# Will this change to a Trainium2 kernel pass its check?

The kernel runs 3 model parts in a row (w2v, aftf, olmo1) on the 8 cores of one Trainium2 chip. It is written with Tile and Bass and kept as a source tree under src/, which a build step joins into one file. The check builds it, runs it in the instruction-level simulator with the race detector on, and compares the outputs with a reference. The source before the change passes.

## The change

~~~diff
--- a/src/aftf/load.py
+++ b/src/aftf/load.py
@@ -14,11 +14,9 @@
 def positions(K):
     return [blocked(K, "pos", "aftf_pos")]
 def early(K):
-    return [
-        *(folded(K, f"w{n}2", "aftf_w_" + n) for n in "kvq"),
-        folded(K, "wup2", "aftf_w_mup"),
-        blocked(K, "wdn2", "aftf_w_mdown"),
-    ]
+    return [folded(K, f"w{n}2", "aftf_w_" + n) for n in "kvq"]
+def mlp(K):
+    return [folded(K, "wup2", "aftf_w_mup"), blocked(K, "wdn2", "aftf_w_mdown")]
 def late(K):
     return [blocked(K, "wo2", "aftf_w_o")]
 
--- a/src/common/mlp.py
+++ b/src/common/mlp.py
@@ -28,7 +28,7 @@
             s.last(s.act, hid, a[p.vec], a.pair[3])
             banks.give(s.act.tick(nc.scalar.activation(out=out, in_=ps, func=ACTF.Gelu_apprx_tanh, bias=b)))
             yield
-def down(K, s, p, banks, tiles):
+def down(K, s, p, banks, tiles, dve=True):
     nc, a, T = K.nc, K.A, p.T
     w, hid = a[p.wdn], a[p.hid]
     s.pe.wait(*banks.emptied[-1:])
@@ -37,18 +37,18 @@
             ps = banks.take(nr * T)
             for k in range(4):
                 mm = nc.tensor.matmul(ps, lhsT=w[:, k, 128 * j : 128 * j + 128], rhs=hid[:, k, r0 * T : r0 * T + nr * T], start=k == 0, stop=k == 3)
-            e, copy = ((s.dve, nc.vector.tensor_copy), (s.act, nc.scalar.copy))[banks.i % 2]
+            e, copy = (s.dve, nc.vector.tensor_copy) if dve and banks.i % 2 == 0 else (s.act, nc.scalar.copy)
             e.wait(s.pe.tick(mm))
             out = a[f"{p.ps}{j // 4}"]
             s.last(s.pe, w, hid)
             s.last(e, out, a.pair[3])
             banks.give(e.tick(copy(out[:, r0 : r0 + nr, T * (j % 4) : T * (j % 4) + T], ps.rearrange("p (s t) -> p s t", t=T))))
             yield
-def run(K, p, ups=(), downs=(), loads=()):
+def run(K, p, ups=(), downs=(), loads=(), dve=True):
     a = K.A
     with section(K, f"mlp_{p.hid}_{len(ups)}{len(downs)}") as s:
         banks = Banks(K, s)
-        for steps in (up(K, s, p, banks, ups), down(K, s, p, banks, downs)):
+        for steps in (up(K, s, p, banks, ups), down(K, s, p, banks, downs, dve)):
             for _ in steps:
                 if banks.i == 1:
                     K.stream.put(K, s, loads, (s.pe, 1))
--- a/src/common/warm.py
+++ b/src/common/warm.py
@@ -1,9 +1,11 @@
 from src.common.section import section
+def matmuls(K, ps, n):
+    ident = K.A["ident"]
+    for _ in range(n):
+        step = K.nc.tensor.matmul(ps, lhsT=ident[:, :], rhs=ident[:, :].unsqueeze(1).broadcast_to([128, 4, 128]), start=True, stop=True)
+    return step
 def run(K, n):
     with section(K, "warm") as s:
-        ident = K.A["ident"]
-        for _ in range(n):
-            step = K.nc.tensor.matmul(K.A.bank(7)[:, 0:128], lhsT=ident[:, :], rhs=ident[:, :], start=True, stop=True)
-        s.pe.tick(step)
-        s.last(s.pe, ident, K.A.pair[3])
+        s.pe.tick(matmuls(K, K.A.bank(7), n))
+        s.last(s.pe, K.A["ident"], K.A.pair[3])
 
--- a/src/schedule.py
+++ b/src/schedule.py
@@ -28,39 +28,38 @@
     load_(K, "first", load.first(K))
     load.entered(K)
     consts.make(K)
+    load_(K, "late_rows", load.late_rows(K))
     K.read_rank()
     load_(K, "kept", load.kept(K) + load.after(K))
     with exchange.round_of(K, 6, "h0_1", "mixA_d", "mixB_d", "hA_d", "pA_d0", "pA_d1"):
         w2v_enter.run(K)
         gather(K, "h0_1", "h0_s")
-        load.late_columns(K)
-        both = attend.Attend(K, (w2v.A, w2v.B))
-        attend.steps(K, both, 12, qkv.Rest(K, load.second(K)))
+        both, dense = attend.Attend(K, (w2v.A, w2v.B)), qkv.Dense(K)
+        attend.steps(K, both, 12, qkv.Rest(K, load.project(K)))
         scatter(K, "mixA_d", "mixA_s")
-        attend.steps(K, both, 5, kept=attend.FLIPS)
-        project.matmuls(K, A, olmo1_load.vectors(K) + olmo1_load.gate_up(K, "up00", "up01"))
+        attend.steps(K, both, 5, dense, kept=attend.FLIPS)
+        project.matmuls(K, A, load.up(K) + olmo1_load.vectors(K) + olmo1_load.gate_up(K, "up00"))
         project.statistics(K, A)
         project.norm(K, A)
         project.columns(K, A)
         gather(K, "hA_d", "hA_s")
         project.bias(K, A)
         olmo1_load.cast(K)
-        attend.steps(K, both, 7)
+        attend.steps(K, both, 7, dense)
         scatter(K, "mixB_d", "mixB_s")
         tables.load(K, ACTF.Gelu_apprx_tanh)
+        mlp.run(K, A, range(4), loads=load.down(K) + olmo1_load.gate_up(K, "up01", "gate00") + aftf_load.positions(K))
         fold = olmo1_fold.Fold(K, 0)
         olmo1_fold.steps(K, fold, 8)
-        mlp.run(K, A, range(4), loads=load.third(K) + olmo1_load.gate_up(K, "gate00", "gate01") + aftf_load.positions(K) + aftf_load.early(K) + aftf_load.vectors(K))
-        mlp.run(K, A, downs=range(4))
+        mlp.run(K, A, downs=range(4), dve=False)
         scatter(K, "pA_d0", "pA_s0")
-        mlp.run(K, A, downs=range(4, 8))
+        mlp.run(K, A, downs=range(4, 8), dve=False)
         pA = scatter(K, "pA_d1", "pA_s1", later=True)
         project.matmuls(K, B)
         project.statistics(K, B)
         pA()
-        aftf_load.cast(K)
     with exchange.round_of(K, 5, "x1_d", "hB_d", "mix2_d", "h2_d0", "h2_d1"):
-        finish.run(K, A, ("stg2", 0), olmo1_load.gate_up(K, "up11"))
+        finish.run(K, A, ("stg2", 0), olmo1_load.gate_up(K, "gate01") + aftf_load.early(K) + aftf_load.vectors(K))
         enter.run(K, a["yA"])
         project.columns(K, aftf_groups.ENTER)
         x1 = gather(K, "x1_d", "x1_s", later=True)
@@ -73,11 +72,12 @@
         near.flip(K)
         olmo1_fold.steps(K, fold, 4)
         warm.run(K, 20)
-        mix.run(K, aftf_load.late(K))
+        aftf_load.cast(K)
+        mix.run(K, aftf_load.late(K) + aftf_load.mlp(K))
         scatter(K, "mix2_d", "mix2_s")
         olmo1_fold.steps(K, fold)
         mlp.run(K, B, (0, 1))
-        project.matmuls(K, P, olmo1_load.gate_up(K, "up10", "gate10"))
+        project.matmuls(K, P, olmo1_load.gate_up(K, "up10", "up11", "gate10"))
         project.statistics(K, P)
         project.norm(K, P)
         mlp.run(K, B, (2,))
--- a/src/w2v/attend.py
+++ b/src/w2v/attend.py
@@ -26,9 +26,11 @@
         if 0 <= i - 4 < n:
             self.copied.append(copy(K, s, self.todo[i - 4], i - 4, *self.flipped[i - 4]))
         if rest:
-            rest.step(s, i)
+            rest.go(s, i, 0)
         if i < n:
             self.exps.append(weigh(K, s, self.todo[i], i, self.exps[-2:-1], [m for m, _ in self.flipped[i - 4 : i - 3]]))
+        if rest:
+            rest.go(s, i, 1)
         if 0 <= i - 3 < n:
             self.flipped.append(flip(K, s, i - 3, FLIPS[(i - 3) % 2], self.scaled[i - 3], self.copied[-2:-1]))
         if 0 <= i - 1 < n:
--- a/src/w2v/enter.py
+++ b/src/w2v/enter.py
@@ -1,42 +1,44 @@
-from src.common import norms, vectors
+from src.common import norms, vectors, warm
 from src.common.section import section
 from src.common.types import ACTF, ALU
 from src.w2v import qkv
 from src.w2v.config import D, EPS
-from src.w2v.load import BA, EARLY_COLUMNS, GA
+from src.w2v.load import BA, EARLY_COLUMNS, GA, LATE_COLUMNS
 ROWS, X = 80, 5
 GROUPS = ((0, 1), (2, 3), (4,))
 def run(K):
     nc, a, st = K.nc, K.A, K.A["st1"]
     with section(K, "enter_w2v") as s:
-        columns = s.pe.tick(vectors.flip(K, a.bank(7)[:, 0:18], a["rows0"], EARLY_COLUMNS))
+        early, late = a.bank(7)[:, 0:18], a.bank(7)[:, 32:53]
+        vectors.flip(K, early, a["rows0"], EARLY_COLUMNS)
+        columns = s.pe.tick(vectors.flip(K, late, a["rows1"], LATE_COLUMNS))
+        warm.matmuls(K, a.bank(6), 9)
         sums = [sums_of(K, s, t) for t in (3, 4)]
         for t in (0, 1):
             ready = norms.stats(s, nc, a[f"xt{t}"], st[:, t, :])
         for t in (0, 1):
             ready = norms.mean_var(s, nc, st[:, t, :], ready)
-        ready = {0: norms.rstd(s, nc, st[:, 0:2, :], EPS, a["power"][:, 0:2], ready)}
-        two = norms.mean_var(s, nc, st[:, 2, :], norms.stats(s, nc, a["xt2"], st[:, 2, :]))
-        norms.moments(s, nc, st[:, 3, :], D, sums[0])
-        ready[1] = norms.rstd(s, nc, st[:, 2:4, :], EPS, a["power"][:, 0:2], (s.dve, s.dve.n))
-        flipped = [flip(K, s, t, normalize(K, s, t, ready[0])) for t in (0, 1)]
+        first = norms.rstd(s, nc, st[:, 0:2, :], EPS, a["power"][:, 0:2], ready)
+        norms.mean_var(s, nc, st[:, 2, :], norms.stats(s, nc, a["xt2"], st[:, 2, :]))
+        flipped = [flip(K, s, t, normalize(K, s, t, first)) for t in (0, 1)]
         s.dve.wait(columns)
-        s.act.wait(s.dve.tick(nc.vector.tensor_copy(a["vec0"][:, :], a.bank(7)[:, 0:18])))
+        nc.vector.tensor_copy(a["vec1"][:, 0:21], late)
+        s.act.wait(s.dve.tick(nc.vector.tensor_copy(a["vec0"][:, :], early)))
         sc = st[0:ROWS, X, :]
         rows = norms.stats(s, nc, a["xe1"], sc)
         rows = norms.rstd(s, nc, sc, EPS, a["power"][0:ROWS, 0:1], norms.mean_var(s, nc, sc, rows))
         done = {0: emptied(K, s, 0, flipped[-1])}
-        ready[2] = norms.rstd(s, nc, st[:, 4:5, :], EPS, a["power"][:, 0:1], norms.moments(s, nc, st[:, 4, :], D, sums[1]))
-        keys, asked = keys_of(K, s, 0, done[0]), queries_of(K, s, 0)
-        taken = biased(K, s, 0, keys)
+        second = norms.rstd(s, nc, st[:, 2:4, :], EPS, a["power"][:, 0:2], norms.moments(s, nc, st[:, 3, :], D, sums[0]))
         s.dve.wait(rows)
         x = s.dve.tick(norms.normalize(nc, a["xe1"][:, :], a["xe1"][:, :], sc))
+        third = norms.rstd(s, nc, st[:, 4:5, :], EPS, a["power"][:, 0:1], norms.moments(s, nc, st[:, 4, :], D, sums[1]))
+        keys = keys_of(K, s, 0, done[0])
         sent = row_columns(K, s, x)
-        flipped = [flip(K, s, t, normalize(K, s, t, ready[1])) for t in (2, 3)]
+        taken, asked = biased(K, s, 0, keys), queries_of(K, s, 0)
+        flipped = [flip(K, s, t, normalize(K, s, t, second)) for t in (2, 3)]
         stored = [values_of(K, s, t, 6, sent[0]) for t in (0, 1)]
-        last = normalize(K, s, 4, ready[2])
+        last, asked = normalize(K, s, 4, third), asking(K, s, 0, asked)
         done[1] = emptied(K, s, 1, flipped[-1])
-        asked = asking(K, s, 0, asked)
         stored = qkv.valued(K, s, s.act, 0, 2, a.bank(6)[:, 0:256], stored[-1])
         flipped = flip(K, s, 4, last, *done[0])
         keys, more = keys_of(K, s, 1, [taken, *done[1]]), queries_of(K, s, 1, asked)
@@ -48,10 +50,11 @@
         biased(K, s, 2, keys)
         asking(K, s, 2, more)
         qkv.valued(K, s, s.dve, 4, 1, a.bank(6)[:, 0:128], values_of(K, s, 4, 6, stored))
-        s.last(s.pe, a["rows0"], a["ones"], a["ident"], a["xe1"], a["h0_0"], *(a[f"w{n}1"] for n in "qkv"), *(a[f"xt{t}"] for t in range(5)))
+        s.last(s.pe, a["rows0"], a["rows1"], a["ones"], a["ident"], a["xe1"], a["h0_0"], *(a[f"w{n}1"] for n in "qkv"), *(a[f"xt{t}"] for t in range(5)))
         s.last(s.pool, st, a["power"])
         for e in (s.act, s.dve):
             s.last(e, a["h0_0"], a["vec0"], st, *a.pair)
+        s.last(s.dve, a["vec1"])
         s.last(s.act, a["sq"], a["xt3"], a["xt4"])
 def sums_of(K, s, t):
     x, junk, sc = K.A[f"xt{t}"], K.A["sq"][:, 2 * (t % 2) : 2 * (t % 2) + 2, :], K.A["st1"][:, t, :]
--- a/src/w2v/load.py
+++ b/src/w2v/load.py
@@ -1,6 +1,5 @@
 from concourse import bass
 from src.common import vectors
-from src.common.section import section
 from src.common.stream import blocked, folded
 from src.w2v.config import A, B, rows
 GA, BA, BQ, BK = 0, 8, 16, 17
@@ -14,17 +13,14 @@
     t = [(xt[t], xt[t][:, :], x[128 * t : 128 * t + 128, :]) for t in range(5)]
     v = {n: vectors.row(K, "rows0", "w2v_" + n, c) for n, c in EARLY.items()}
     w = {n: folded(K, f"w{n}1", "w2v_w_" + n) for n in "kqv"}
-    return [*t[0:2], v["g_a"], v["b_a"], v["b_k"], v["b_q"], *t[2:4], w["k"], w["q"], w["v"], t[4]]
+    return [*t[0:4], v["g_a"], v["b_a"], v["b_k"], v["b_q"], t[4], w["k"], w["q"], w["v"]]
 def entered(K):
     nc, x, xe = K.nc, K.ins["w2v_x"], K.A["xe1"]
     rank = nc.scalar.partition_id()
     nc.scalar.dma_start(out=xe[0:64, :], in_=x[bass.ds(rank * 64 + 640, 64), :])
     nc.scalar.dma_start(out=xe[64:80, :], in_=x[bass.ds(rank * 16 + 1152, 16), :])
-    for n, c in LATE.items():
-        _, dst, src = vectors.row(K, "rows1", "w2v_" + n, c)
-        nc.scalar.dma_start(out=dst, in_=src)
-    _, dst, src = vectors.row(K, "bo1", "w2v_b_o", 0)
-    nc.scalar.dma_start(out=dst, in_=src)
+def late_rows(K):
+    return [vectors.row(K, "rows1", "w2v_" + n, c) for n, c in LATE.items()] + [vectors.row(K, "bo1", "w2v_b_o", 0)]
 def kept(K):
     out = []
     for g in (A, B):
@@ -34,15 +30,10 @@
     return out
 def after(K):
     return [(K.A["bd1"], K.A["bd1"][:, :], K.ins["w2v_b_down"][:].unsqueeze(0).broadcast_to([96, 1024]))]
-def second(K):
-    return [blocked(K, "wo1", "w2v_w_o"), folded(K, "wup1", "w2v_w_up")]
-def third(K):
+def project(K):
+    return [blocked(K, "wo1", "w2v_w_o")]
+def up(K):
+    return [folded(K, "wup1", "w2v_w_up")]
+def down(K):
     return [blocked(K, "wdn1", "w2v_w_down")]
-def late_columns(K):
-    with section(K, "vectors_w2v") as s:
-        ps = K.A.bank(7)[:, 0:21]
-        s.dve.wait(s.pe.tick(vectors.flip(K, ps, K.A["rows1"], LATE_COLUMNS)))
-        s.dve.tick(K.nc.vector.tensor_copy(K.A["vec1"][:, 0:21], ps))
-        s.last(s.pe, K.A["rows1"], K.A["ones"])
-        s.last(s.dve, K.A["vec1"], K.A.pair[3])
 
--- a/src/w2v/qkv.py
+++ b/src/w2v/qkv.py
@@ -1,3 +1,4 @@
+from src.common import warm
 from src.common.types import ACTF, ALU
 from src.w2v.config import BLOCK
 from src.w2v.load import BK, BQ
@@ -27,55 +28,78 @@
 def parity(cols, odd):
     return cols.rearrange("p (i two) -> p i two", two=2)[:, :, odd]
 class Rest:
-    STEPS = {3: "keys", 4: "more", 5: "values", 6: "queries_b0", 7: "more_values", 8: "flip_values", 9: "queries_b1"}
+    CHUNKS = {2: (1, 1), 3: (2, 1), 4: (1, 0), 5: (1, 1), 6: (1, 1), 7: (1, 1), 8: (1, 1), 9: (1, 1), 10: (1, 1)}
     def __init__(self, K, loads):
-        self.K, self.h0, self.h1, self.marks, self.loads = K, K.A["h0_0"], K.A["h0_1"], [], loads
-    def step(self, s, i):
-        s.pe.wait(*self.marks)
-        if i in self.STEPS:
-            self.s = s
-            self.marks.append(getattr(self, self.STEPS[i])(self.K.A.bank(7)))
+        self.K, self.h0, self.h1, self.marks, self.loads, self.ps = K, K.A["h0_0"], K.A["h0_1"], [], loads, K.A.bank(7)
+        self.pieces = self.all()
+    def go(self, s, i, place):
+        self.s = s
+        if not place:
+            s.pe.wait(*self.marks)
+        n = self.CHUNKS.get(i, (0, 0))[place]
+        for _ in range(n):
+            next(self.pieces)
+        if n:
             s.last(s.pe, self.h0, self.h1, *(self.K.A[f"w{n}1"] for n in "qkv"))
-            s.last(self.marks[-1][0], self.K.A.pair[3])
-    def project(self, ps, w, cols):
-        return self.s.pe.tick(features(self.K, ps, w, cols))
-    def keys(self, ps):
-        full = self.project(ps, "wk1", lambda k: self.h1[:, :, 80 * k : 80 * k + 64])
-        self.K.stream.put(self.K, self.s, self.loads, full)
-        return biased(self.K, self.s, BLOCK, 512, ps, full)
-    def more(self, ps):
-        K, s, kT, b = self.K, self.s, self.K.A["kT"], self.K.A["vec0"][:, BK : BK + 1]
-        self.project(ps[:, 0:128], "wk1", lambda k: self.h1[:, :, 80 * k + 64 : 80 * k + 80])
-        full = self.project(ps[:, 128:320], "wq1", lambda k: self.some(k, 1))
-        s.dve.wait(full)
+            s.last(s.act, self.K.A.pair[3])
+            s.last(s.dve, self.K.A.pair[3])
+    def project(self, ps, w, cols, by):
+        self.s.pe.wait(*self.marks)
+        for k in range(8):
+            step = self.K.nc.tensor.matmul(ps, lhsT=self.K.A[w][:, k, :], rhs=cols(k), start=k == 0, stop=k == 7)
+            if k < 7 and k % by == by - 1:
+                yield
+        self.full = self.s.pe.tick(step)
+    def all(self):
+        K, ps, h0, h1, kT, b = self.K, self.ps, self.h0, self.h1, self.K.A["kT"], self.K.A["vec0"][:, BK : BK + 1]
+        first, rest = (lambda k: h1[:, :, 80 * k : 80 * k + 64]), (lambda k: h1[:, :, 80 * k + 64 : 80 * k + 80])
+        yield from self.project(ps, "wk1", first, 2)
+        K.stream.put(K, self.s, self.loads, self.full)
+        self.marks.append(biased(K, self.s, BLOCK, 512, ps, self.full))
+        yield
+        yield from self.project(ps[:, 0:128], "wk1", rest, 8)
+        yield
+        yield from self.project(ps[:, 128:320], "wq1", lambda k: self.some(k, 1), 8)
+        s = self.s
+        s.dve.wait(self.full)
         s.last(s.dve, kT)
         s.dve.tick(K.nc.vector.tensor_scalar(out=kT[:, BLOCK + 512 : BLOCK + 640], in0=ps[:, 0:128], scalar1=b, scalar2=None, op0=ALU.add))
-        return queries(K, s, "A", 320, 192, ps[:, 128:320], full)
+        self.marks.append(queries(K, s, "A", 320, 192, ps[:, 128:320], self.full))
+        yield
+        yield from self.project(ps[:, 0:320], "wq1", lambda k: parity(h0[:, k, :], 0), 3)
+        self.marks.append(queries(K, self.s, "B", 0, 320, ps[:, 0:320], self.full))
+        yield
+        yield from self.project(ps, "wv1", first, 2)
+        self.transposed(ps, 0, 512)
+        yield
+        yield from self.project(ps[:, 0:128], "wv1", rest, 8)
+        self.transposed(ps[:, 0:128], 512, 128)
+        yield
+        s, vT = self.s, K.A["vT"]
+        s.pe.wait(*self.marks)
+        for t in range(5):
+            step = K.nc.tensor.transpose(K.A.half(7)[:, 128 * t : 128 * t + 128], vT[:, 128 * t : 128 * t + 128], K.A["ident"][:, :])
+        s.last(s.pe, vT, K.A["ident"])
+        s.last(s.act, vT)
+        self.marks.append(valued(K, s, s.act, 5, 5, K.A.half(7)[:, 0:640], s.pe.tick(step)))
+        yield
+        yield from self.project(ps[:, 0:192], "wq1", lambda k: self.some(k, 0), 8)
+        yield
+        yield from self.project(ps[:, 192:320], "wq1", lambda k: h1[:, 6:8, 80 * k : 80 * k + 64], 8)
+        yield
+        yield from self.project(ps[:, 320:448], "wq1", rest, 8)
+        self.marks.append(queries(K, self.s, "B", 320, 448, ps[:, 0:448], self.full))
+        yield
     def some(self, k, odd):
         return self.h1[:, 0:6, 80 * k : 80 * k + 64].rearrange("p r (i two) -> p r i two", two=2)[:, :, :, odd]
-    def values(self, ps):
-        return self.transposed(ps, 0, 512, self.project(ps, "wv1", lambda k: self.h1[:, :, 80 * k : 80 * k + 64]))
-    def more_values(self, ps):
-        ps = ps[:, 0:128]
-        self.vT = self.transposed(ps, 512, 128, self.project(ps, "wv1", lambda k: self.h1[:, :, 80 * k + 64 : 80 * k + 80]))
-        return self.vT
-    def transposed(self, ps, c, n, full):
-        self.s.act.wait(full)
-        return self.s.act.tick(self.K.nc.scalar.copy(self.K.A["vT"][:, c : c + n], ps))
-    def flip_values(self, _):
-        K, ps = self.K, self.K.A.half(7)[:, 0:640]
-        self.s.pe.wait(self.vT)
-        for t in range(5):
-            step = K.nc.tensor.transpose(ps[:, 128 * t : 128 * t + 128], K.A["vT"][:, 128 * t : 128 * t + 128], K.A["ident"][:, :])
-        self.s.last(self.s.pe, K.A["vT"], K.A["ident"])
-        self.s.last(self.s.act, K.A["vT"])
-        return valued(K, self.s, self.s.act, 5, 5, ps, self.s.pe.tick(step))
-    def queries_b0(self, ps):
-        full = self.project(ps[:, 0:320], "wq1", lambda k: parity(self.h0[:, k, :], 0))
-        return queries(self.K, self.s, "B", 0, 320, ps[:, 0:320], full)
-    def queries_b1(self, ps):
-        self.project(ps[:, 0:192], "wq1", lambda k: self.some(k, 0))
-        self.project(ps[:, 192:320], "wq1", lambda k: self.h1[:, 6:8, 80 * k : 80 * k + 64])
-        full = self.project(ps[:, 320:448], "wq1", lambda k: self.h1[:, :, 80 * k + 64 : 80 * k + 80])
-        return queries(self.K, self.s, "B", 320, 448, ps[:, 0:448], full)
+    def transposed(self, ps, c, n):
+        self.s.act.wait(self.full)
+        self.marks.append(self.s.act.tick(self.K.nc.scalar.copy(self.K.A["vT"][:, c : c + n], ps)))
+class Dense:
+    def __init__(self, K):
+        self.K = K
+    def go(self, s, i, place):
+        if place:
+            warm.matmuls(self.K, self.K.A.bank(7), 1)
+            s.last(s.pe, self.K.A["ident"], self.K.A.pair[3])
 
~~~

## Review

The diff moves loads, adds dense warm matmuls and changes the section order in src/schedule.py. What order of sections, rounds and loads surrounds the moved calls in that file?

~~~text
$ cat -n src/schedule.py | sed -n '1,80p'
1	from src.aftf import enter, mix, near
2	from src.aftf import groups as aftf_groups
3	from src.aftf import load as aftf_load
4	from src.aftf import plan as aftf_plan
5	from src.common import arena, consts, exchange, finish, mlp, project, stores, tables, warm
6	from src.common.context import Kernel
7	from src.common.types import ACTF
8	from src.olmo1 import down, gateup
9	from src.olmo1 import enter as olmo1_enter
10	from src.olmo1 import fold as olmo1_fold
11	from src.olmo1 import load as olmo1_load
12	from src.olmo1 import plan as olmo1_plan
13	from src.w2v import attend, load, qkv
14	from src.w2v import enter as w2v_enter
15	from src.w2v import config as w2v
16	from src.w2v import plan as w2v_plan
17	from src.w2v.groups import GROUP
18	PLAN = {**consts.PLAN, **w2v_plan.PLAN, **aftf_plan.PLAN, **olmo1_plan.PLAN}
19	def run(tc, ins, outs):
20	    nc = tc.nc
21	    with nc.sbuf_tensor("arena", [128, arena.SIZE // 4], arena.F32) as slab:
22	        K = Kernel(tc, ins, outs, arena.Arena(nc, slab, PLAN))
23	        with tc.manual_schedule():
24	            stages(K)
25	def stages(K):
26	    a, load_ = K.A, K.stream.issue
27	    A, B, (C, D), P = GROUP["A"], GROUP["B"], aftf_groups.STRIPES, aftf_groups.PROJECT
28	    load_(K, "first", load.first(K))
29	    load.entered(K)
30	    consts.make(K)
31	    K.read_rank()
32	    load_(K, "kept", load.kept(K) + load.after(K))
33	    with exchange.round_of(K, 6, "h0_1", "mixA_d", "mixB_d", "hA_d", "pA_d0", "pA_d1"):
34	        w2v_enter.run(K)
35	        gather(K, "h0_1", "h0_s")
36	        load.late_columns(K)
37	        both = attend.Attend(K, (w2v.A, w2v.B))
38	        attend.steps(K, both, 12, qkv.Rest(K, load.second(K)))
39	        scatter(K, "mixA_d", "mixA_s")
40	        attend.steps(K, both, 5, kept=attend.FLIPS)
41	        project.matmuls(K, A, olmo1_load.vectors(K) + olmo1_load.gate_up(K, "up00", "up01"))
42	        project.statistics(K, A)
43	        project.norm(K, A)
44	        project.columns(K, A)
45	        gather(K, "hA_d", "hA_s")
46	        project.bias(K, A)
47	        olmo1_load.cast(K)
48	        attend.steps(K, both, 7)
49	        scatter(K, "mixB_d", "mixB_s")
50	        tables.load(K, ACTF.Gelu_apprx_tanh)
51	        fold = olmo1_fold.Fold(K, 0)
52	        olmo1_fold.steps(K, fold, 8)
53	        mlp.run(K, A, range(4), loads=load.third(K) + olmo1_load.gate_up(K, "gate00", "gate01") + aftf_load.positions(K) + aftf_load.early(K) + aftf_load.vectors(K))
54	        mlp.run(K, A, downs=range(4))
55	        scatter(K, "pA_d0", "pA_s0")
56	        mlp.run(K, A, downs=range(4, 8))
57	        pA = scatter(K, "pA_d1", "pA_s1", later=True)
58	        project.matmuls(K, B)
59	        project.statistics(K, B)
60	        pA()
61	        aftf_load.cast(K)
62	    with exchange.round_of(K, 5, "x1_d", "hB_d", "mix2_d", "h2_d0", "h2_d1"):
63	        finish.run(K, A, ("stg2", 0), olmo1_load.gate_up(K, "up11"))
64	        enter.run(K, a["yA"])
65	        project.columns(K, aftf_groups.ENTER)
66	        x1 = gather(K, "x1_d", "x1_s", later=True)
67	        project.norm(K, B)
68	        project.columns(K, B)
69	        x1()
70	        gather(K, "hB_d", "hB_s")
71	        project.bias(K, B)
72	        near.weigh(K)
73	        near.flip(K)
74	        olmo1_fold.steps(K, fold, 4)
75	        warm.run(K, 20)
76	        mix.run(K, aftf_load.late(K))
77	        scatter(K, "mix2_d", "mix2_s")
78	        olmo1_fold.steps(K, fold)
79	        mlp.run(K, B, (0, 1))
80	        project.matmuls(K, P, olmo1_load.gate_up(K, "up10", "gate10"))
~~~

src/schedule.py lines 61 to 76 show that aftf_load.cast runs today before finish, enter and project.columns for aftf_groups.ENTER; the diff places it after warm. What does cast in src/aftf/load.py write, and which tiles do its vector rows fill?

~~~text
$ cat -n src/aftf/load.py | sed -n '1,50p'
1	from src.aftf.config import BA, BK, BM, BQ, BUP, BV, GA, GM
2	from src.common.stream import blocked, folded
3	def vectors(K):
4	    i, t, loads = K.ins, K.A["vec2_b"], []
5	    for name, c, n in (("g_a", GA, 8), ("b_a", BA, 8), ("b_q", BQ, 1), ("b_k", BK, 1), ("b_v", BV, 1), ("g_m", GM, 8), ("b_m", BM, 8)):
6	        loads.append((t, t[:, c : c + n], i["aftf_" + name][:].rearrange("(p k) -> p k", k=n)))
7	    loads.append((t, t[:, BUP : BUP + 4], i["aftf_b_mup"][:].rearrange("(j p) -> p j", p=128), "by elements"))
8	    loads.append((K.A["bkrow"], K.A["bkrow"][:, :], i["aftf_b_k"][:].unsqueeze(0)))
9	    for n, src in (("bo2", "b_o"), ("bd2", "b_mdown")):
10	        loads.append((K.A[n], K.A[n][:, :], i["aftf_" + src][:].unsqueeze(0).broadcast_to([64, 1024])))
11	    return loads
12	def cast(K):
13	    K.nc.gpsimd.tensor_copy(K.A["vec2"][:, 0:39], K.A["vec2_b"][:, 0:39])
14	def positions(K):
15	    return [blocked(K, "pos", "aftf_pos")]
16	def early(K):
17	    return [
18	        *(folded(K, f"w{n}2", "aftf_w_" + n) for n in "kvq"),
19	        folded(K, "wup2", "aftf_w_mup"),
20	        blocked(K, "wdn2", "aftf_w_mdown"),
21	    ]
22	def late(K):
23	    return [blocked(K, "wo2", "aftf_w_o")]
~~~

Lines 12 and 13 show that cast copies vec2_b into vec2 on gpsimd, outside any section, and lines 3 to 7 fill vec2_b. Hazard one: a reader of vec2 that now stands before cast. Which lines over src/ name vec2, vec2_b or ENTER?

~~~text
$ grep -rnE 'vec2|ENTER|\.vec\b|"vec|vec=' src
src/olmo1/plan.py:25:    "vec3": (197 * KB + 320, (128, 16), F32, 0, 15),
src/olmo1/plan.py:26:    "vec3_b": (197 * KB + 384, (128, 16), BF16, 0, 5),
src/olmo1/fold.py:17:        high, g, t = a[f"{w}{self.c}1"], a["vec3"], a[f"ft{self.c}{self.i % 3}"]
src/olmo1/fold.py:23:        low, g, t = a[f"{w}{self.c}0"], a["vec3"], a[f"ft{self.c}{(self.i - 1) % 3}"]
src/olmo1/load.py:2:    t = K.A["vec3_b"]
src/olmo1/load.py:5:    K.nc.gpsimd.tensor_copy(K.A["vec3"][:, :], K.A["vec3_b"][:, :])
src/schedule.py:65:        project.columns(K, aftf_groups.ENTER)
src/common/section.py:2:ENGINES = ("tensor", "scalar", "vector", "gpsimd")
src/common/mlp.py:26:            b, out = a[p.vec][:, p.bup + j : p.bup + j + 1], hid[:, j, r0 * T : r0 * T + nr * T]
src/common/mlp.py:28:            s.last(s.act, hid, a[p.vec], a.pair[3])
src/common/project.py:44:    z, h, vec = a[p.z], a[p.h], a[p.vec]
src/aftf/mix.py:30:    vec, m = a["vec2"], a["negmax"]
src/aftf/groups.py:3:ENTER = SimpleNamespace(T=MINE, at=0, z="zg2", h="x1_s", vec="vec2", gain=GA, bias=BA, banks=(4, 5))
src/aftf/groups.py:7:        T=32, at=32 * h, z="zg2", h=f"h2_s{h}", vec="vec2", gain=GM, bias=BM, banks=((4, 5), (0, 2))[h], hd=f"h2_d{h}", wup="wup2", hid=f"hid2_{h}", bup=BUP,
src/aftf/plan.py:32:    "vec2": (197 * KB + 160, (128, 40), F32, 0, 15),
src/aftf/plan.py:33:    "vec2_b": (198 * KB, (128, 40), BF16, 0, 7),
src/aftf/load.py:4:    i, t, loads = K.ins, K.A["vec2_b"], []
src/aftf/load.py:13:    K.nc.gpsimd.tensor_copy(K.A["vec2"][:, 0:39], K.A["vec2_b"][:, 0:39])
src/w2v/groups.py:7:        T=g.mine, mix=f"mix{n}_d", w="wo1", bias_row="bo1", halves=((0, 2), (6, 7))["AB".index(n)], xb=f"x{n}b", x="x" + n, z="zg", h=f"h{n}_s", scratch="stg1", row="AB".index(n), vec="vec1", gain=GM, bias=BM, eps=EPS,
src/w2v/plan.py:48:    "vec0": (198 * KB + 576, (128, 18), F32, 0, 2),
src/w2v/plan.py:49:    "vec1": (197 * KB, (128, 40), F32, 0, 13),
src/w2v/enter.py:24:        s.act.wait(s.dve.tick(nc.vector.tensor_copy(a["vec0"][:, :], a.bank(7)[:, 0:18])))
src/w2v/enter.py:54:            s.last(e, a["h0_0"], a["vec0"], st, *a.pair)
src/w2v/enter.py:79:    nc, vec = K.nc, K.A["vec0"]
src/w2v/attend.py:95:        step = nc.vector.tensor_scalar(out=dst, in0=src, scalar1=a["vec1"][:, BV : BV + 1], scalar2=None, op0=ALU.add)
src/w2v/attend.py:96:    s.last(s.dve, mixed, a["vec1"], a.pair[2])
src/w2v/load.py:42:    with section(K, "vectors_w2v") as s:
src/w2v/load.py:45:        s.dve.tick(K.nc.vector.tensor_copy(K.A["vec1"][:, 0:21], ps))
src/w2v/load.py:47:        s.last(s.dve, K.A["vec1"], K.A.pair[3])
src/w2v/qkv.py:14:    s.last(s.act, K.A["kT"], K.A["vec0"])
src/w2v/qkv.py:15:    bias = K.A["vec0"][:, BK : BK + 1]
src/w2v/qkv.py:18:    q, b = K.A["q" + g], K.A["vec0"][:, BQ : BQ + 1]
src/w2v/qkv.py:20:    s.last(s.dve, q, K.A["vec0"])
src/w2v/qkv.py:47:        K, s, kT, b = self.K, self.s, self.K.A["kT"], self.K.A["vec0"][:, BK : BK + 1]
~~~

The grep shows ENTER at src/aftf/groups.py line 3 with vec="vec2", cast in src/aftf/load.py line 13 as the one named writer, and src/common/project.py line 44 fetching a[p.vec]. Does project.columns really read those columns for this group, and with what waits?

~~~text
$ cat -n src/common/project.py | sed -n '1,75p'
1	from src.common import norms
2	from src.common.section import section
3	from src.common.types import ACTF, ALU
4	def matmuls(K, p, loads=()):
5	    nc, a, T = K.nc, K.A, p.T
6	    mix, w = a[p.mix], a[p.w]
7	    with section(K, "project_" + p.x) as s:
8	        for half, bank in enumerate(p.halves):
9	            ps, cols = a.bank(bank)[0:T, :], slice(512 * half, 512 * half + 512)
10	            if p.bias_row:
11	                nc.tensor.matmul(ps, lhsT=a["ones"][0:1, 0:T], rhs=a[p.bias_row][0:1, cols], start=True, stop=False)
12	                s.last(s.pe, a["ones"], a[p.bias_row])
13	            for r in range(8):
14	                mm = nc.tensor.matmul(ps, lhsT=mix[:, r, :], rhs=w[:, r, cols], start=r == 0 and not p.bias_row, stop=r == 7)
15	                if half == r == 0:
16	                    K.stream.put(K, s, loads, s.pe.tick(mm))
17	            s.free(s.pe.tick(mm), a.pair[bank // 2])
18	        s.last(s.pe, mix, w)
19	def statistics(K, p):
20	    nc, a, T = K.nc, K.A, p.T
21	    x, xb, sc = a[p.x], a[p.xb], a[p.scratch][0:T, p.row, :]
22	    with section(K, "stats_" + p.x) as s:
23	        for half, bank in enumerate(p.halves):
24	            ps, cols = a.bank(bank), slice(512 * half, 512 * half + 512)
25	            s.dve.wait(s.dve.tick(nc.vector.tensor_tensor(out=x[:, cols], in0=xb[:, cols], in1=ps[0:T, :], op=ALU.add)))
26	            s.last(s.dve, a.pair[bank // 2])
27	            ready = s.dve.tick(nc.vector.bn_stats(out=sc[:, 2 + 6 * half : 8 + 6 * half], in_=x[:, cols]))
28	        norms.rstd(s, nc, sc, p.eps, a["power"][0:T, 0:1], norms.mean_var(s, nc, sc, ready))
29	        s.last(s.dve, x, xb)
30	        s.last(s.pool, a["power"], a[p.scratch])
31	def norm(K, p):
32	    nc, a, T = K.nc, K.A, p.T
33	    x, z, sc = a[p.x], a[p.z], a[p.scratch][0:T, p.row, :]
34	    with section(K, "norm_" + p.x) as s:
35	        s.dve.tick(norms.normalize(nc, z[0:T, :], x[:, :], sc))
36	        s.last(s.dve, x, z, a[p.scratch])
37	def bias(K, p):
38	    x, after = K.A[p.x], K.A[p.after]
39	    with section(K, "bias_" + p.x) as s:
40	        s.pool.tick(K.nc.gpsimd.tensor_tensor(out=x[:, :], in0=x[:, :], in1=after[0 : p.T, :], op=ALU.add))
41	        s.last(s.pool, x, after)
42	def columns(K, p):
43	    nc, a, T = K.nc, K.A, p.T
44	    z, h, vec = a[p.z], a[p.h], a[p.vec]
45	    with section(K, "columns_" + p.h) as s:
46	        for half, clock in enumerate((s.dve, s.act)):
47	            ps, chunks = a.half(p.banks[half]), (range(5), range(5, 8))[half]
48	            for i, k in enumerate(chunks):
49	                x = z[p.at : p.at + T, :].rearrange("p (f k) -> p f k", k=8)[:, :, k]
50	                step = nc.tensor.transpose(ps[:, T * i : T * i + T], x, a["ident"][p.at : p.at + T, p.at : p.at + T])
51	            clock.wait(s.pe.tick(step))
52	            for i, k in enumerate(chunks):
53	                g, b = vec[:, p.gain + k : p.gain + k + 1], vec[:, p.bias + k : p.bias + k + 1]
54	                out, in_ = h[:, k, :], ps[:, T * i : T * i + T]
55	                if half:
56	                    step = nc.scalar.activation(out=out, in_=in_, func=ACTF.Identity, bias=b, scale=g)
57	                else:
58	                    step = nc.vector.tensor_scalar(out=out, in0=in_, scalar1=g, scalar2=b, op0=ALU.mult, op1=ALU.add)
59	            clock.tick(step)
60	            s.last(clock, h, vec, a.pair[p.banks[half] // 2])
61	        s.last(s.pe, z, a["ident"])
~~~

vec2 needs the meaning of its plan entry, since src/aftf/plan.py line 32 gives (197 * KB + 160, (128, 40), F32, 0, 15) and earlier tiles may hold the bytes. How does the arena make a tile and treat its predecessors?

~~~text
$ grep -rnE . src/common/arena.py
1:from src.common.types import BF16, F32
2:SIZE = 207 * 1024
3:PAIRS = 4
4:ROOT = {"y0_root": [1280, 1024], "y1_root0": [256, 1024], "y1_root1": [256, 1024], "y2_root0": [256, 1536], "y2_root1": [256, 512]}
5:def width(shape, dtype):
6:    n = 4 if dtype == F32 else 2
7:    for d in shape[1:]:
8:        n *= d
9:    return n
10:def check(plan):
11:    rows = [(o, o + width(s, t), a, b, n) for n, (o, s, t, a, b) in plan.items()]
12:    for i, (lo, hi, a, b, n) in enumerate(rows):
13:        assert hi <= SIZE and lo % 32 == 0, f"{n} ends at {hi}"
14:        for lo2, hi2, a2, b2, n2 in rows[:i]:
15:            assert hi <= lo2 or hi2 <= lo or b < a2 or b2 < a, f"{n} and {n2} share bytes in stages {max(a, a2)}..{min(b, b2)}"
16:class Arena:
17:    def __init__(self, nc, slab, plan):
18:        check(plan)
19:        base = nc.lookup_mloc(slab).addr
20:        self.t = {n: nc.alloc_sbuf_tensor_at(n, list(s), t, offset=base + o) for n, (o, s, t, _, _) in plan.items()}
21:        for name, shape in ROOT.items():
22:            self.t[name] = nc.dram_tensor(name, shape, BF16)
23:        self.pair = [nc.alloc_psum_tensor(f"pair{i}", [128, 2, 512], F32) for i in range(PAIRS)]
24:    def __getitem__(self, name):
25:        return self.t[name]
26:    def bank(self, i):
27:        return self.pair[i // 2][:, i % 2, :]
28:    def half(self, i):
29:        return self.pair[i // 2][:, i % 2, :].bitcast(BF16)
~~~

src/common/project.py lines 44 to 60 do read gain and bias columns of vec on scalar and vector, so for ENTER the reads of vec2 stand before the moved cast; src/common/arena.py lines 16 to 20 allocate at fixed offsets and write nothing. What orders a section's accesses against work outside it, in src/common/section.py, named by line 2 of project.py?

~~~text
$ cat -n src/common/section.py | sed -n '1,80p'
1	from contextlib import contextmanager
2	ENGINES = ("tensor", "scalar", "vector", "gpsimd")
3	def whole(t):
4	    return t[tuple(slice(None) for _ in t.shape)]
5	class Clock:
6	    def __init__(self, section, engine, sem):
7	        self.section, self.engine, self.sem, self.n, self.seen = section, engine, sem, 0, {}
8	    def tick(self, step):
9	        step.then_inc(self.sem, 1)
10	        self.n += 1
11	        return self, self.n
12	    def wait(self, *marks):
13	        for clock, n in marks:
14	            if clock.section is self.section and self.seen.get(clock, 0) < n:
15	                self.seen[clock] = n
16	                self.engine.wait_ge(clock.sem, n)
17	class Section:
18	    def __init__(self, nc, sems, done):
19	        self.done, self.at_end, self.loads = done, {}, {}
20	        self.sp = Clock(self, nc.sync, None)
21	        self.clocks = [Clock(self, getattr(nc, e), sem) for e, sem in zip(ENGINES, sems)]
22	        self.pe, self.act, self.dve, self.pool = self.clocks
23	    def free(self, mark, *tensors):
24	        self.done.setdefault((mark[0].sem, mark[1]), []).extend(map(whole, tensors))
25	    def last(self, clock, *tensors):
26	        for t in tensors:
27	            self.at_end[clock, t.name] = t
28	    def close(self):
29	        for (clock, _), t in self.at_end.items():
30	            self.free((clock, clock.n), t)
31	        for c in self.clocks:
32	            if c.n:
33	                self.done.setdefault((c.sem, c.n), [])
34	@contextmanager
35	def section(K, name):
36	    done = {}
37	    with K.nc.named_scope(name), K.tc.tile_critical(name=name, done=done):
38	        s = Section(K.nc, K.sems, done)
39	        yield s
40	        s.close()
~~~

The arena lines did not show how a read of unwritten bytes is reported. Do docs/ state what the simulator does with a read of SBUF that nothing has written?

~~~text
$ grep -rnE '[Uu]ninit|unwritten|never written|not been written|[Nn]a[Nn]' docs
(library or docs, not printed)
~~~

The entries of vec1, vec2 and vec3 are to be compared with what else lies at 197 KB. Which plan entries name offsets from 195 to 199 KB?

~~~text
$ grep -rnE '19[5-9] \* KB|pos"|"w[kvq]2"|"wup2"|"wdn2"|"yA"|"zg2"' src
src/olmo1/plan.py:25:    "vec3": (197 * KB + 320, (128, 16), F32, 0, 15),
src/olmo1/plan.py:26:    "vec3_b": (197 * KB + 384, (128, 16), BF16, 0, 5),
src/olmo1/enter.py:6:    sc, z, x = a["stg2"][0:32, 2, :], a["zg2"], y[0:32, :]
src/olmo1/enter.py:15:    z, z3 = a["zg2"], a["z3_s"]
src/schedule.py:64:        enter.run(K, a["yA"])
src/schedule.py:92:        stores.send_stripes(K, a["y0_root"], w2v.A.stripes, a["yA"])
src/aftf/mix.py:33:        k, full = project(K, s, 0, "wk2", a["bkrow"][:, :])
src/aftf/mix.py:39:        v, full = project(K, s, 1, "wv2")
src/aftf/mix.py:46:        q, full = project(K, s, 2, "wq2")
src/aftf/mix.py:57:        s.last(s.pe, a["x1_d"], a["wk2"], a["wv2"], a["wq2"], a["bkrow"], a["ones"], a["ident"], a["nearT"])
src/aftf/groups.py:3:ENTER = SimpleNamespace(T=MINE, at=0, z="zg2", h="x1_s", vec="vec2", gain=GA, bias=BA, banks=(4, 5))
src/aftf/groups.py:4:PROJECT = SimpleNamespace(T=MINE, mix="mix2_d", w="wo2", bias_row=None, halves=(0, 2), xb="xC", x="xC", z="zg2", scratch="stg2", row=1, eps=EPS, after="bd2")
src/aftf/groups.py:7:        T=32, at=32 * h, z="zg2", h=f"h2_s{h}", vec="vec2", gain=GM, bias=BM, banks=((4, 5), (0, 2))[h], hd=f"h2_d{h}", wup="wup2", hid=f"hid2_{h}", bup=BUP,
src/aftf/groups.py:8:        wdn="wdn2", ps=f"p2_{h}_s", pd=f"p2_{h}_d", x="xC", y="y2",
src/aftf/near.py:8:    pos, m = a["pos"], a["negmax"]
src/aftf/near.py:20:    pos, nearT = a["pos"], a["nearT"]
src/aftf/plan.py:4:    "pos": (42 * KB, (128, 4, 512), BF16, 0, 9),
src/aftf/plan.py:6:    "wq2": (22 * KB, (128, 8, 128), BF16, 5, 10),
src/aftf/plan.py:7:    "wk2": (24 * KB, (128, 8, 128), BF16, 5, 10),
src/aftf/plan.py:8:    "wv2": (20 * KB, (128, 8, 128), BF16, 5, 10),
src/aftf/plan.py:9:    "wup2": (26 * KB, (128, 8, 512), BF16, 5, 14),
src/aftf/plan.py:10:    "wdn2": (34 * KB, (128, 4, 1024), BF16, 5, 14),
src/aftf/plan.py:23:    "zg2": (205 * KB, (64, 1024), BF16, 8, 15),
src/aftf/plan.py:30:    "bo2": (199 * KB, (64, 1024), BF16, 5, 8),
src/aftf/plan.py:32:    "vec2": (197 * KB + 160, (128, 40), F32, 0, 15),
src/aftf/plan.py:33:    "vec2_b": (198 * KB, (128, 40), BF16, 0, 7),
src/aftf/plan.py:34:    "stg2": (197 * KB + 512, (128, 3, 16), F32, 4, 15),
src/aftf/plan.py:35:    "negmax": (198 * KB + 512, (128, 8), F32, 0, 10),
src/aftf/plan.py:36:    "bkrow": (198 * KB + 128, (1, 128), BF16, 0, 10),
src/aftf/enter.py:11:        s.dve.tick(norms.normalize(nc, a["zg2"][:, :], x[:, :], sc))
src/aftf/enter.py:13:        s.last(s.dve, x, a["zg2"], a["stg2"])
src/aftf/load.py:15:    return [blocked(K, "pos", "aftf_pos")]
src/aftf/load.py:19:        folded(K, "wup2", "aftf_w_mup"),
src/aftf/load.py:20:        blocked(K, "wdn2", "aftf_w_mdown"),
src/w2v/plan.py:44:    "yA": (193 * KB, (64, 1024), BF16, 8, 10),
src/w2v/plan.py:45:    "yB": (195 * KB, (96, 1024), BF16, 13, 14),
src/w2v/plan.py:48:    "vec0": (198 * KB + 576, (128, 18), F32, 0, 2),
src/w2v/plan.py:49:    "vec1": (197 * KB, (128, 40), F32, 0, 13),
src/w2v/plan.py:53:    "stg1": (197 * KB + 768, (128, 2, 16), F32, 4, 13),
~~~

section.py line 37 wraps sections in tile_critical, and lines 12 to 16 wait on marks of the same section. plan.py line 32 gives vec2 its own bytes 197 KB + 160 to + 320 through stages 0 to 15, beside vec1 and vec3. The docs lines did not show how a read of unwritten SBUF ends. Which library lines report one, at build or in the run?

~~~text
$ grep -rnE '[Uu]ninit|unwritten|never written|not written|before (it is |being |any )?writ|without (a |any )?writ|no writer|poison' lib/concourse
(library or docs, not printed)
~~~

Hazard two: the diff moves the load of gate01 from the mlp.run just after the eight fold steps (src/schedule.py line 53) to finish, later still. The vec2 grep showed src/olmo1/fold.py lines 17 and 23 reading a[f"{w}{self.c}1"] and a[f"{w}{self.c}0"]. Which tiles do the first eight steps of Fold(K, 0) read?

~~~text
$ cat -n src/olmo1/fold.py | sed -n '1,50p'
1	from src.common.section import section
2	from src.common.types import ALU
3	class Fold:
4	    def __init__(self, K, c):
5	        self.K, self.c, self.i, self.scaled, self.added = K, c, 0, [], []
6	        self.todo = [(w, k) for w in ("up", "gate") for k in range(8)]
7	    def into(self, s):
8	        self.s = s
9	    def step(self):
10	        if self.i < len(self.todo):
11	            self.scaled.append(self.scale(*self.todo[self.i]))
12	        if 0 < self.i <= len(self.todo):
13	            self.add(*self.todo[self.i - 1])
14	        self.i += 1
15	    def scale(self, w, k):
16	        s, a, nc = self.s, self.K.A, self.K.nc
17	        high, g, t = a[f"{w}{self.c}1"], a["vec3"], a[f"ft{self.c}{self.i % 3}"]
18	        s.last(s.dve, high, g, t)
19	        s.dve.wait(*self.added[-2:-1])
20	        return s.dve.tick(nc.vector.tensor_scalar(out=t[:, :], in0=high[:, k, :], scalar1=g[:, 8 + k : 9 + k], scalar2=None, op0=ALU.mult))
21	    def add(self, w, k):
22	        s, a, nc = self.s, self.K.A, self.K.nc
23	        low, g, t = a[f"{w}{self.c}0"], a["vec3"], a[f"ft{self.c}{(self.i - 1) % 3}"]
24	        s.dve.wait(self.scaled[self.i - 1])
25	        s.last(s.dve, low, g, t)
26	        w_, gain = low[:, k, :], g[:, k : k + 1]
27	        step = nc.vector.scalar_tensor_tensor(out=w_, in0=w_, scalar=gain, in1=t[:, :], op0=ALU.mult, op1=ALU.add)
28	        self.added.append(s.dve.tick(step))
29	def steps(K, fold, n=None):
30	    left = len(fold.todo) + 1 - fold.i
31	    n = left if n is None else min(n, left)
32	    if not n:
33	        return
34	    with section(K, f"fold{fold.c}{fold.i}") as s:
35	        fold.into(s)
36	        for _ in range(n):
37	            fold.step()
~~~

Hazard two closes on fold.py lines 6, 12 and 31: steps 0 to 7 scale and add up entries, so gate01 is not touched until the later fold. The library grep pointed to timeline_sim.py lines 176 and 287 and bass_interp.py lines 94 and 1171. What do the lines naming an uninitialised-read check say it does in this simulator?

~~~text
$ grep -rnE 'check_uninit|uninitialized|starts_as_poison|read of uninit' lib/concourse
(library or docs, not printed)
~~~

That fold reading leaves hazard three: the diff's go(s, i, 1) calls and project pieces put extra bank 7 matmuls inside attend sections. src/w2v/attend.py is in the diff hunk; which banks do its own steps take, and does any use pair 3 beside Dense?

~~~text
$ cat -n src/w2v/attend.py | sed -n '1,75p'
1	from src.common.section import section
2	from src.common.types import ACTF, ALU, AX
3	from src.w2v.config import BLOCK
4	from src.w2v.load import BV
5	def units(g, b):
6	    q0, n = g.spans[b]
7	    return [(g, b, e, q0 + 128 * i, 128 * i) for i in range(n // 128) for e in range(2)] + [(g, b, None, q0 + n - 64, n - 64)]
8	def pieces(g, b):
9	    q, end = g.spans[b][0], sum(g.spans[b])
10	    while q < end:
11	        stop = min(end, (q // 256 + 1) * 256)
12	        yield q - g.spans[b][0], q // 256, q % 256 // 32, (stop - q) // 32
13	        q = stop
14	FLIPS = (4, 6)
15	class Attend:
16	    def __init__(self, K, groups):
17	        self.K, self.s, self.i = K, None, 0
18	        self.todo = [u for g in groups for b in range(2) for u in units(g, b)]
19	        self.exps, self.scaled, self.flipped, self.copied, self.mixed = [], [], [], [], []
20	    def into(self, s):
21	        self.s = s
22	    def ends(self, i):
23	        return 0 <= i < len(self.todo) and (i + 1 == len(self.todo) or self.todo[i + 1][:2] != self.todo[i][:2])
24	    def step(self, rest=None):
25	        K, s, i, n = self.K, self.s, self.i, len(self.todo)
26	        if 0 <= i - 4 < n:
27	            self.copied.append(copy(K, s, self.todo[i - 4], i - 4, *self.flipped[i - 4]))
28	        if rest:
29	            rest.step(s, i)
30	        if i < n:
31	            self.exps.append(weigh(K, s, self.todo[i], i, self.exps[-2:-1], [m for m, _ in self.flipped[i - 4 : i - 3]]))
32	        if 0 <= i - 3 < n:
33	            self.flipped.append(flip(K, s, i - 3, FLIPS[(i - 3) % 2], self.scaled[i - 3], self.copied[-2:-1]))
34	        if 0 <= i - 1 < n:
35	            self.scaled.append(scale(K, s, i - 1, self.exps[i - 1]))
36	        if self.ends(i - 4):
37	            self.mixed.append(mix(K, s, *self.todo[i - 4][:2], self.copied[-2:], self.mixed[-1:]))
38	        self.i += 1
39	def weigh(K, s, unit, i, pair_free, p_free):
40	    nc, a = K.nc, K.A
41	    g, b, e, q0, _ = unit
42	    q, kT, pair, p, att = a["q" + g.name], a["kT"], a.pair[i % 2], a[f"p{i % 4}"], a["att1"]
43	    st = att[:, i, :]
44	    s.pe.wait(*pair_free)
45	    for half in range(2):
46	        c = BLOCK * b + 320 * half
47	        for e1 in (0, 1) if e is None else (e,):
48	            rows = slice(64 * e1, 64 * e1 + 64)
49	            out, cols = (pair[rows, half, 0:320], slice(q0, q0 + 64)) if e is None else (pair[:, half, 0:320], slice(q0, q0 + 128))
50	            step = nc.tensor.matmul(out, lhsT=q[rows, cols], rhs=kT[rows, c : c + 320], start=True, stop=True)
51	    s.dve.wait(s.pe.tick(step))
52	    top = s.dve.tick(nc.vector.tensor_reduce(out=st[:, 0:1], in_=pair[:, :, 0:320], axis=AX.XY, op=ALU.max, negate=True))
53	    s.act.wait(top, *p_free)
54	    out = p[:, :].rearrange("p (h c) -> p h c", h=2)
55	    s.last(s.pe, q, kT)
56	    s.last(s.act, pair, att, p)
57	    return s.act.tick(nc.scalar.activation(out=out, in_=pair[:, :, 0:320], func=ACTF.Exp, bias=st[:, 0:1], scale=1.0, accum_out=st[:, 1:2]))
58	def scale(K, s, i, ready):
59	    nc, p, att = K.nc, K.A[f"p{i % 4}"], K.A["att1"]
60	    st = att[:, i, :]
61	    s.dve.wait(ready)
62	    s.dve.wait(s.dve.tick(nc.vector.reciprocal(st[:, 2:3], st[:, 1:2])))
63	    s.last(s.dve, p, att)
64	    return s.dve.tick(nc.vector.tensor_scalar(out=p[:, :], in0=p[:, :], scalar1=st[:, 2:3], scalar2=None, op0=ALU.mult))
65	def flip(K, s, i, bank, ready, bank_free):
66	    nc, p, ps = K.nc, K.A[f"p{i % 4}"], K.A.half(bank)
67	    s.pe.wait(ready, *bank_free)
68	    for r in range(5):
69	        step = nc.tensor.transpose(ps[:, 128 * r : 128 * r + 128], p[:, 128 * r : 128 * r + 128], K.A["ident"][:, :])
70	    s.last(s.pe, p, K.A["ident"], K.A.pair[bank // 2])
71	    return s.pe.tick(step), bank
72	def copy(K, s, unit, i, ready, bank):
73	    nc, a = K.nc, K.A
74	    _, b, e, _, c = unit
75	    cols = a.half(bank)[:, 0:640].rearrange("p (r t) -> p r t", r=5)
~~~

The attend lines show flips in FLIPS banks 4 and 6 and scores in pairs 0 and 1; bank 7 shares only pair 3 with bank 6. The library grep shows check_uninitialized_reads at True by default in timeline_sim.py line 176, while the handling itself was not read. The forecast rests on vec2: does the check report its columns read before cast writes them?

## Verdict

1. The change moves weight loads, adds dense matmuls, and moves aftf_load.cast from the end of the first round (src/schedule.py line 61) to after warm.run, just before mix.run.
2. src/aftf/load.py line 13 writes vec2 from vec2_b. The grep for vec2 over src/ shows no other named write.
3. src/schedule.py line 65 runs project.columns with aftf_groups.ENTER, whose vec is vec2 (src/aftf/groups.py line 3). src/common/project.py lines 53 to 58 read its gain and bias columns on vector and scalar.
4. Before, cast stood four lines ahead of that read, so it supplied the values. Now cast follows, and no order between a later write and an earlier read can supply them.
5. vec2 owns 197 KB + 160 to 197 KB + 320 for stages 0 to 15 (src/aftf/plan.py line 32). vec1 ends at + 160 and vec3 starts at + 320, so those neighbours do not fill it. The bytes are likely still unwritten poison, and the simulator's uninitialised-read check is on by default.
6. The move of gate01 is closed: fold.py lines 6 and 11 make the first eight steps touch up entries, and gate01 is loaded in finish before the later fold.
7. Still open: the new order of rows1 and vec1, the Rest pieces in bank 7, and the load queues; these weigh less than step 4. The likely result is a bad read of vec2 in columns_x1_s.

Forecast: bad read.

## The check

~~~text
tile_stack_w2v_aftf_olmo1.py: 39 modules, 1398 lines
E   concourse.bass_interp.WorkerFailure: Worker process crashed during simulation: 1 (exit code 1), 2 (exit code 1), 3 (exit code 1), 4 (exit code 1), 5 (exit code 1), 6 (exit code 1), 7 (exit code 1), 8 (exit code 1)
E   Worker 1 raised RuntimeError: Attempt to read data for sbuf tensor timed_kernel/vec2_199 (id: 112) accessed memory that's uninitialized [len(self.mem_ids) = 153]
E   caused by RuntimeError: in instruction I-1653: OpDebugInfo(OpDebugInfoData { op_name: None, tensorizer_id: None, filename: Some("tile_stack_w2v_aftf_olmo1.py"), lineno: Some(622), bass_funcname: Some("common_project__columns"), kernel_name: Some("test_tile_stack_w2v_aftf_olmo1:timed_kernel/columns_x1_s"), 
E   (The other workers' errors are in this exception's `raised`, and on stderr.)
1 failed
~~~

## Finding the cause

The output shows that vec2 was uninitialised at the read in columns_x1_s. A cure must run cast after its vector loads and before that section. Where does src/schedule.py now issue those loads and cast, and what stands between them?

~~~text
$ cat -n src/schedule.py | sed -n '46,100p'
46	        project.bias(K, A)
47	        olmo1_load.cast(K)
48	        attend.steps(K, both, 7, dense)
49	        scatter(K, "mixB_d", "mixB_s")
50	        tables.load(K, ACTF.Gelu_apprx_tanh)
51	        mlp.run(K, A, range(4), loads=load.down(K) + olmo1_load.gate_up(K, "up01", "gate00") + aftf_load.positions(K))
52	        fold = olmo1_fold.Fold(K, 0)
53	        olmo1_fold.steps(K, fold, 8)
54	        mlp.run(K, A, downs=range(4), dve=False)
55	        scatter(K, "pA_d0", "pA_s0")
56	        mlp.run(K, A, downs=range(4, 8), dve=False)
57	        pA = scatter(K, "pA_d1", "pA_s1", later=True)
58	        project.matmuls(K, B)
59	        project.statistics(K, B)
60	        pA()
61	    with exchange.round_of(K, 5, "x1_d", "hB_d", "mix2_d", "h2_d0", "h2_d1"):
62	        finish.run(K, A, ("stg2", 0), olmo1_load.gate_up(K, "gate01") + aftf_load.early(K) + aftf_load.vectors(K))
63	        enter.run(K, a["yA"])
64	        project.columns(K, aftf_groups.ENTER)
65	        x1 = gather(K, "x1_d", "x1_s", later=True)
66	        project.norm(K, B)
67	        project.columns(K, B)
68	        x1()
69	        gather(K, "hB_d", "hB_s")
70	        project.bias(K, B)
71	        near.weigh(K)
72	        near.flip(K)
73	        olmo1_fold.steps(K, fold, 4)
74	        warm.run(K, 20)
75	        aftf_load.cast(K)
76	        mix.run(K, aftf_load.late(K) + aftf_load.mlp(K))
77	        scatter(K, "mix2_d", "mix2_s")
78	        olmo1_fold.steps(K, fold)
79	        mlp.run(K, B, (0, 1))
80	        project.matmuls(K, P, olmo1_load.gate_up(K, "up10", "up11", "gate10"))
81	        project.statistics(K, P)
82	        project.norm(K, P)
83	        mlp.run(K, B, (2,))
84	        for p in (C, D):
85	            project.columns(K, p)
86	            gather(K, p.hd, p.h)
87	        project.bias(K, P)
88	        mlp.run(K, B, (3,), (0, 1))
89	        fold = olmo1_fold.Fold(K, 1)
90	        olmo1_fold.steps(K, fold, 8)
91	    with exchange.round_of(K, 7, "p2_0_d0", "p2_0_d1", "z3_d", "pB_d0", "pB_d1", "y0_root", "y1_root0"):
92	        stores.send_stripes(K, a["y0_root"], w2v.A.stripes, a["yA"])
93	        mlp.run(K, C, range(4), range(4), loads=olmo1_load.down(K, "dn00"))
94	        scatter(K, "p2_0_d0", "p2_0_s0")
95	        mlp.run(K, C, downs=range(4, 8))
96	        scatter(K, "p2_0_d1", "p2_0_s1")
97	        mlp.run(K, B, downs=(2, 3, 4))
98	        finish.run(K, C, ("stg2", 2), olmo1_load.gate_up(K, "gate11"))
99	        olmo1_enter.run(K, a["y2"])
100	        mlp.run(K, B, downs=(5, 6))
~~~

The schedule passes aftf_load.vectors as loads of finish.run. Whether a cast placed after it can see the data depends on when the stream issues them. What does src/common/stream.py do with loads handed to put, and on which mark do they wait?

~~~text
$ cat -n src/common/stream.py | sed -n '1,70p'
1	from src.common.section import section, whole
2	RING = 8
3	class Stream:
4	    def __init__(self, tc):
5	        self.ring = [tc.alloc_semaphore(f"load{i}") for i in range(RING)]
6	        self.turn = 0
7	    def put(self, K, s, loads, *marks):
8	        s.sp.wait(*marks)
9	        for tensor, dst, src, *slow in loads:
10	            sem = self.ring[self.turn % RING]
11	            n = s.loads.get(sem.num, 0)
12	            if self.turn >= RING:
13	                K.nc.sync.wait_ge(sem, n)
14	            s.loads[sem.num] = n + 16
15	            K.nc.sync.dma_start(out=dst, in_=src, allow_slow_non_contiguous=bool(slow)).then_inc(sem, 16)
16	            s.done.setdefault((sem, n + 16), []).append(whole(tensor))
17	            self.turn += 1
18	    def issue(self, K, name, loads):
19	        with section(K, "load_" + name) as s:
20	            self.put(K, s, loads)
21	def folded(K, name, src, k=8):
22	    t = K.A[name]
23	    return t, whole(t), K.ins[src][:, :].rearrange("(p k) n -> p k n", k=k)
24	def blocked(K, name, src):
25	    t = K.A[name]
26	    return t, whole(t), K.ins[src][:, :].rearrange("(k p) n -> p k n", p=128)
~~~

The second side is the section that hosts the loads. At which point of src/common/finish.py are they put, and which mark do they follow?

~~~text
$ cat -n src/common/finish.py | sed -n '1,50p'
1	from src.common.section import section
2	from src.common.types import ALU
3	def run(K, p, stats=None, loads=()):
4	    nc, a, T, ident = K.nc, K.A, p.T, K.A["ident"]
5	    x, y, rows = a[p.x], a[p.y], slice(p.at, p.at + T)
6	    parts = [a[f"{p.pd}{h}"] for h in range(2)]
7	    with section(K, f"finish_{p.y}{p.at}") as s:
8	        summed = []
9	        for h, (e, copy) in enumerate(((s.dve, nc.vector.tensor_copy), (s.act, nc.scalar.copy))):
10	            ps = a.bank(h)[:, 0 : 4 * T]
11	            for r in range(8):
12	                mm = nc.tensor.matmul(ps, lhsT=ident[:, :], rhs=parts[h][:, r, :], start=r == 0, stop=r == 7)
13	            full = s.pe.tick(mm)
14	            K.stream.put(K, s, () if h else loads, full)
15	            e.wait(full)
16	            summed.append(e.tick(copy(parts[h][:, 0, :], ps)))
17	            s.last(e, parts[h], a.pair[0])
18	        for h in range(2):
19	            ps, cols = a.half(2 + h)[rows, 0:512], slice(512 * h, 512 * h + 512)
20	            s.pe.wait(summed[h])
21	            for j in range(4):
22	                mm = nc.tensor.transpose(ps[:, 128 * j : 128 * j + 128], parts[h][:, 0, T * j : T * j + T], ident[:, :])
23	            s.dve.wait(s.pe.tick(mm))
24	            done = s.dve.tick(nc.vector.tensor_tensor(out=y[rows, cols], in0=x[rows, cols], in1=ps, op=ALU.add))
25	            if stats:
26	                s.dve.wait(done)
27	                s.dve.tick(nc.vector.bn_stats(out=a[stats[0]][rows, stats[1], 2 + 6 * h : 8 + 6 * h], in_=y[rows, cols]))
28	                s.last(s.dve, a[stats[0]])
29	        s.last(s.pe, *parts, ident)
30	        s.last(s.dve, x, y, a.pair[1])
~~~

Between finish and columns stands enter.run, where a cast could also be placed. Does src/aftf/enter.py use the gpsimd engine, which would wait behind a cast placed before it?

~~~text
$ cat -n src/aftf/enter.py | sed -n '1,30p'
1	from src.aftf.config import EPS
2	from src.common import norms
3	from src.common.section import section
4	from src.common.types import ALU
5	def run(K, x):
6	    nc, a = K.nc, K.A
7	    sc = a["stg2"][0:64, 0, :]
8	    with section(K, "enter_aftf") as s:
9	        ready = norms.mean_var(s, nc, sc)
10	        s.dve.wait(norms.rstd(s, nc, sc, EPS, a["power"][0:64, 0:1], ready))
11	        s.dve.tick(norms.normalize(nc, a["zg2"][:, :], x[:, :], sc))
12	        s.pool.tick(nc.gpsimd.tensor_tensor(out=a["xC"][:, :], in0=x[:, :], in1=a["bo2"][:, :], op=ALU.add))
13	        s.last(s.dve, x, a["zg2"], a["stg2"])
14	        s.last(s.pool, x, a["xC"], a["bo2"], a["power"])
~~~

stream.py line 15 issues the loads inside finish, after its first matmul mark, and enter.py line 12 already has gpsimd use bo2, a tile of the same vector loads. A cast after enter.run stays clear of the statistics. Does the kernel pass with it there?

The message names vec2 as uninitialized in common_project__columns, scope columns_x1_s. That scope is project.columns(K, aftf_groups.ENTER), src/schedule.py line 64, which reads gain and bias from vec2 (src/common/project.py lines 53 to 58). The diff put aftf_load.cast, which writes vec2 from vec2_b (src/aftf/load.py line 13), at schedule.py line 75, after near and warm. The read thus precedes the write in the program. The source vec2_b is loaded in finish.run at line 62, so cast must stand after line 62 and before line 64. Placed after enter.run, it leaves enter's gpsimd work ahead of it, and that work already waits for bo2 from the same vector loads.

~~~diff
--- a/src/schedule.py
+++ b/src/schedule.py
@@ -61,6 +61,7 @@
     with exchange.round_of(K, 5, "x1_d", "hB_d", "mix2_d", "h2_d0", "h2_d1"):
         finish.run(K, A, ("stg2", 0), olmo1_load.gate_up(K, "gate01") + aftf_load.early(K) + aftf_load.vectors(K))
         enter.run(K, a["yA"])
+        aftf_load.cast(K)
         project.columns(K, aftf_groups.ENTER)
         x1 = gather(K, "x1_d", "x1_s", later=True)
         project.norm(K, B)
@@ -72,7 +73,6 @@
         near.flip(K)
         olmo1_fold.steps(K, fold, 4)
         warm.run(K, 20)
-        aftf_load.cast(K)
         mix.run(K, aftf_load.late(K) + aftf_load.mlp(K))
         scatter(K, "mix2_d", "mix2_s")
         olmo1_fold.steps(K, fold)
~~~

The kernel likely builds and passes: vec2 is written before its first read, and the new load groups stay where the change put them. The hazards left open on bank 7 and the load order are the remaining risk.

~~~text
tile_stack_w2v_aftf_olmo1.py: 39 modules, 1398 lines
Relative error of output 0 in the simulator: 3.680e-03
Relative error of output 1 in the simulator: 4.888e-03
Relative error of output 2 in the simulator: 5.939e-03
1 passed
~~~

The fix was run again with one part left out at a time (lines of the changed kernel):
- src/schedule.py:64: needed; without it: E   concourse.bass_interp.WorkerFailure: Worker process crashed during simulation: 1 (exit code 1), 3 (exit code 1), 5 (exit code 1), 6 (exit code 1), 7 (exit code 1), 8 (exit code 1)
- src/schedule.py:75: not needed, the check passes without it.

What is left of the fix, which passes:

~~~diff
--- a/src/schedule.py
+++ b/src/schedule.py
@@ -61,6 +61,7 @@
     with exchange.round_of(K, 5, "x1_d", "hB_d", "mix2_d", "h2_d0", "h2_d1"):
         finish.run(K, A, ("stg2", 0), olmo1_load.gate_up(K, "gate01") + aftf_load.early(K) + aftf_load.vectors(K))
         enter.run(K, a["yA"])
+        aftf_load.cast(K)
         project.columns(K, aftf_groups.ENTER)
         x1 = gather(K, "x1_d", "x1_s", later=True)
         project.norm(K, B)
~~~

## Why

The change moved aftf_load.cast in src/schedule.py from the end of the first round to just before mix.run. That call copies vec2_b into vec2 on gpsimd. project.columns with aftf_groups.ENTER, which now stands ahead of it, reads gain and bias from vec2 (src/common/project.py, lines 53 to 58). The run stopped in columns_x1_s with vec2 reported uninitialized. A cast added between enter.run and that call made the check pass, with the late cast removed or kept; with neither, workers crashed again. In these runs the kernel failed when no cast into vec2 stood ahead of the ENTER columns in src/schedule.py, and passed when one did.

Read before the verdict: src/schedule.py:1-80, src/aftf/load.py:1-50, src/common/project.py:1-75, src/common/section.py:1-80, src/olmo1/fold.py:1-50, src/w2v/attend.py:1-75.
